# Will this change to a Trainium2 kernel pass its check?

The kernel runs 3 model parts in a row (pythia1b, helium, granmoe) on the 8 cores of one Trainium2 chip. It is written with Tile and Bass and kept as a source tree under src/, which a build step joins into one file. The check builds it, runs it in the instruction-level simulator with the race detector on, and compares the outputs with a reference. The source before the change passes.

## The change

~~~diff
--- a/src/common/order.py
+++ b/src/common/order.py
@@ -10,10 +10,14 @@
         inst.then_inc(self.sem, by)
         self.n += by
         return self, self.n
+def flat(marks):
+    for mark in marks:
+        if isinstance(mark, list):
+            yield from flat(mark)
+        elif mark is not None:
+            yield mark
 def wait(engine, *marks):
-    for mark in marks:
-        if mark is None:
-            continue
+    for mark in flat(marks):
         count, value = mark
         if value > count.entry and value > count.seen.get(engine, 0):
             engine.wait_ge(count.sem, value - count.entry)
@@ -39,8 +43,9 @@
     def __exit__(self, *exc):
         if exc[0] is None:
             for bank in self.banks.values():
-                if bank.free is not None and bank.free[1] > bank.free[0].entry:
-                    self.frees(bank.free, bank.tensor)
+                for mark in flat([bank.free]):
+                    if mark[1] > mark[0].entry:
+                        self.frees(mark, bank.tensor)
             for count, value, t in self.last.values():
                 self.done.setdefault((count.sem, value - count.entry), []).append(t[:])
             for count in self.k.counts:
--- a/src/common/rows.py
+++ b/src/common/rows.py
@@ -10,12 +10,17 @@
     there = evacuate.copy(k, nc.vector, bank, done, out, src)
     s.frees(done, *(own[j] for j in which))
     s.frees(there, rows)
-def send(k, dst, src, cols=slice(0, 256)):
-    k.x.send_home(dst[:, :, :, :], lambda r: [(dst[:, t, r, cols], src[:, t, 0, cols]) for t in range(2)])
+def send(k, dst, src):
+    k.x.send_home(dst[:, :, :, :], lambda r: [(dst[:, t, r, :], src[:, t, 0, :]) for t in range(2)])
 def send_tiles(k, rows):
     k.x.send_home(rows[:], lambda r: [(rows[:, t, j, r], rows[:, t, j, 0]) for t in range(2) for j in range(2)])
 def store(k, engines, stores):
     for _ in k.x.at_home(*engines):
         for queue, rows, out in stores:
-            queue.dma_start(out=out.rearrange("(t p) n -> p t n", p=Q), in_=rows)
+            if len(rows.shape) == 3 and len(out.shape) == 2:
+                out = out.rearrange("(t p) n -> p t n", p=Q)
+            queue.dma_start(out=out, in_=rows)
+def halves(queues, tensors, out):
+    tiles = out.rearrange("(t p) (r j f) -> t p r j f", p=Q, j=2, f=P)
+    return [(queues[t], rows[:, t], tiles[t, :, :, j]) for j, rows in enumerate(tensors) for t in range(2)]
 
--- a/src/granmoe/norm.py
+++ b/src/granmoe/norm.py
@@ -1,26 +1,12 @@
 from src.common import rms, setup
 from src.common.names import ACT, ALU
-from src.common.order import wait
 from src.granmoe.config import EPS, K, ROWS
-from src.helium.config import LAST
 def rows(k, s):
-    nc, p, he = k.nc, k.gr, k.he
+    nc, p = k.nc, k.gr
     nc.scalar.preload_act_table(ACT.Sqrt)
-    bank = k.banks.next(s)
-    wait(nc.tensor, bank.free)
-    out = bank.f[:, 0:K * ROWS]
-    for r in range(8):
-        nc.tensor.matmul(out, lhsT=k.use(k.ident)[:], rhs=he.last_recv[:, r, :, :], start=r == 0, stop=False, skip_group_check=True)
-    for j in range(2):
-        inst = nc.tensor.matmul(out.rearrange("p (r j t) -> p r j t", r=4, j=2)[:, :, j, :], lhsT=k.ident[:], rhs=k.py.y[j][:, 0:4, LAST], start=False, stop=j == 1, skip_group_check=True)
-    done = k.pe.up(inst)
-    wait(nc.vector, done)
-    bank.free = there = k.dve.up(nc.vector.tensor_copy(out=p.y1[:], in_=out))
-    wait(nc.scalar, there)
     squared = k.act.up(nc.scalar.activation(out=p.sq[:], in_=p.y1[:], func=ACT.Square))
     gain = setup.columns(k, "granmoe_g_a", K).unsqueeze(2).to_broadcast([128, K, ROWS])
-    h = k.dve.up(nc.vector.tensor_tensor(out=p.h[:], in0=p.y1[:], in1=gain, op=ALU.mult), after=there)
-    s.frees(done, he.last_recv, *k.py.y)
+    h = k.dve.up(nc.vector.tensor_tensor(out=p.h[:], in0=p.y1[:], in1=gain, op=ALU.mult))
     s.frees(h, p.y1, p.h)
     s.frees(squared, p.y1)
     return h, squared
--- a/src/granmoe/plan.py
+++ b/src/granmoe/plan.py
@@ -13,7 +13,7 @@
         self.keys = [a("hm", 3072 * j, f"g_keys{j}", [P, 24, 64], BF, (8, 9)) for j in range(3)]
         self.v = [a("att", 5376 + 3072 * j, f"g_v{j}", [P, 24, 64], BF, (5, 10)) for j in range(3)]
         self.kt = a("early", 0, "g_kt", [P, PAIRS, KEYS], BF, (9, 10))
-        self.y1 = a("early", 14336, "g_y1", [P, K, ROWS], BF, (10, 11))
+        self.y1 = a("small", 0, "g_y1", [P, K, ROWS], BF, (0, 11))
         self.sq = a("early", 14720, "g_sq", [P, K, ROWS], BF, (10, 10))
         self.h = a("early", 15104, "g_h", [P, K, ROWS], BF, (10, 10))
         self.root = a("early", 15488, "g_root", [P, ROWS], F32, (10, 10))
--- a/src/granmoe/project.py
+++ b/src/granmoe/project.py
@@ -37,7 +37,7 @@
         src = bank.f[r, 2 * ROWS:3 * ROWS].rearrange("p (b d) -> p b d", d=2)[:, :, d]
         marks.append(count.up(copy(out=p.kt[r, :, 320], in_=src)))
         s.frees(marks[-1], p.qb, p.kt)
-    bank.free = marks[1]
+    bank.free = marks
     s.frees(done, p.rot, p.qkv)
     s.frees(vdone, p.qkv)
     s.frees(vbank.free, p.vn)
--- a/src/helium/down.py
+++ b/src/helium/down.py
@@ -1,17 +1,14 @@
-from src.common import evacuate, matmul
+from src.common import matmul
 from src.common.names import ALU, P
 from src.common.order import wait
-from src.helium.config import FF, LAST, ROWS
+from src.helium.config import FF, ROWS
 def tile(k, s, d):
     nc, p = k.nc, k.he
     bank = k.banks.next(s)
     pairs = [(p.w_down[f // 2][0:n, f % 2, d * P:(d + 1) * P], p.hid[f][0:n]) for f, n in enumerate(FF)]
-    done = ready = matmul.group(k, bank, bank.f[:, 0:ROWS], pairs)
-    if d < 8:
-        ready = evacuate.copy(k, nc.scalar, bank, done, p.last[:, d, :], bank.f[:, LAST])
-        s.frees(ready, p.last)
+    done = matmul.group(k, bank, bank.f[:, 0:ROWS], pairs)
     row, part = k.py.y[d % 2], p.part[d // 8]
-    wait(nc.vector, ready)
+    wait(nc.vector, done)
     bank.free = k.dve.up(nc.vector.scalar_tensor_tensor(out=part[:, d % 8, :], in0=row[:, d // 2, :], scalar=0.125, in1=bank.f[:, 0:ROWS], op0=ALU.mult, op1=ALU.add))
     s.frees(bank.free, part, row)
     return done
--- a/src/helium/plan.py
+++ b/src/helium/plan.py
@@ -18,8 +18,6 @@
         self.hid = [a("hid", 384 * f, f"h_hid{f}", [P, ROWS], BF, (8, 9)) for f in range(len(FF))]
         self.part = [a("part", 6144 + 3072 * j, f"h_part{j}", [P, 8, ROWS], BF, (9, 10)) for j in range(2)]
         self.recv = [a("late", 3072 * j, f"h_recv{j}", [P, 8, ROWS], BF, (9, 11)) for j in range(2)]
-        self.last = a("small", 11520, "last_part", [P, 8, 24], BF, (9, 10))
-        self.last_recv = a("small", 0, "last_recv", [P, 8, 8, 24], BF, (0, 10))
         self.own = [a("small", 7680 + 384 * j, f"h_own{j}", [P, ROWS], BF, (10, 11)) for j in range(2)]
         self.rows = a("mlp", 8192, "h_rows", [96, 2, 2, 8, P], BF, (10, 11))
 
--- a/src/pythia1b/plan.py
+++ b/src/pythia1b/plan.py
@@ -36,6 +36,6 @@
         self.y = [a("late", 6144 + 3072 * j, f"y{j}", [P, 8, HALF], BF, (0, 10)) for j in range(2)]
         self.own = [[a("small", 6144 + 768 * (1 - h) + 384 * j, f"own{h}{j}", [P, HALF], BF, (5, 11)) for j in range(2)] for h in range(2)]
         self.acc = a("small", 9472, "acc", [P, HALF], F32, (6, 6))
-        self.rows = [a("mlp", 16384, "rows0", [Q, 2, 8, 256], BF, (10, 11)), a("small", 8448, "rows1", [Q, 2, 1, 256], BF, (6, 11))]
+        self.rows = [[a("mlp", 16384 + 4096 * j, f"rows0{j}", [Q, 2, 8, P], BF, (10, 11)) for j in range(2)], a("small", 8448, "rows1", [Q, 2, 1, 256], BF, (6, 11))]
         self.late_rows = k.nc.dram_tensor("late_rows", [Q, 2, 8, 256], BF)
 
--- a/src/schedule.py
+++ b/src/schedule.py
@@ -7,6 +7,7 @@
 from src.granmoe import rotation, scores as granmoe_scores
 from src.granmoe.plan import Plan as GranmoePlan
 from src.helium import down as helium_down, fold as helium_fold, gate, load as helium_load, norm as helium_norm
+from src.helium.config import LAST
 from src.helium.plan import Plan as HeliumPlan
 from src.pythia1b import down, fold, load, mix, norm, project, scores, tables, up
 from src.pythia1b.config import EARLY, LATE
@@ -16,7 +17,7 @@
     k = Kernel(tc, ins, outs)
     setup.place(k)
     k.py, k.he, k.gr = PythiaPlan(k), HeliumPlan(k), GranmoePlan(k)
-    targets = [*k.py.recv[LATE], *k.py.recv[EARLY], *k.py.y, k.he.last_recv, *k.he.recv, k.gr.recv, k.he.rows, k.py.rows[EARLY]]
+    targets = [*k.py.recv[LATE], *k.py.recv[EARLY], *k.py.y, k.gr.y1, *k.he.recv, k.gr.recv, k.he.rows, *k.py.rows[EARLY]]
     with tc.manual_schedule():
         k.nc.gpsimd.memset(k.gr.recv[:], 0.0)
         k.x = Exchange(k, [t[:] for t in targets] + [k.py.late_rows[:, :, :, :]], 17)
@@ -104,7 +105,6 @@
     with Section(k) as s:
         down.tiles(k, s, EARLY, EVEN[5:6])
         helium_down.tiles(k, s, range(8))
-    k.x.send(k.he.last_recv[:], k.he.last[:], repeat="R p d t -> S p R d t")
     k.x.scatter_parts(k.he.recv[0][:], k.he.part[0][:])
     with Section(k) as s:
         helium_down.tiles(k, s, range(8, 16))
@@ -113,50 +113,49 @@
 def granmoe(k):
     p, he = k.py, k.he
     with Section(k) as s:
-        down.tiles(k, s, EARLY, EVEN[6:])
+        down.tiles(k, s, EARLY, EVEN[6:7])
+        helium_fold.tile(k, s, 0)
+        down.tiles(k, s, EARLY, EVEN[7:])
+    k.x.send(k.gr.y1[:], he.own[0][:, LAST], repeat="R p t -> S p R t")
+    k.x.scatter_parts(p.recv[EARLY][0][:], p.part[EARLY][0][:])
     out = k.outs[0]
     rows.store(k, [ENG.SP], [(k.nc.sync, p.rows[LATE][:, :, 0], out[192:384, 0:256]),
                             (k.nc.sync, p.late_rows[:, :, 1:8].rearrange("p t r f -> p t (r f)"), out[192:384, 256:])])
     with Section(k) as s:
+        down.tiles(k, s, EARLY, ODD[:4])
+        h, squared = granmoe_norm.rows(k, s)
+        root = granmoe_norm.root(k, s, squared)
+        there = granmoe_project.emit(k, s, h, root)
+        down.tiles(k, s, EARLY, ODD[4:5])
+        new, _ = granmoe_project.turn(k, s, there)
+        down.tiles(k, s, EARLY, ODD[5:])
         helium_fold.arrived(k, s)
-    k.x.scatter_parts(p.recv[EARLY][0][:], p.part[EARLY][0][:])
+    k.x.scatter_parts(p.recv[EARLY][1][:], p.part[EARLY][1][:])
     with Section(k) as s:
         keys.pairs(k, s, range(12))
-        down.tiles(k, s, EARLY, ODD[:5])
-        folded = [helium_fold.tile(k, s, j) for j in range(2)]
-        h, squared = granmoe_norm.rows(k, s)
-        down.tiles(k, s, EARLY, ODD[5:6])
-        root = granmoe_norm.root(k, s, squared)
-        there = granmoe_project.emit(k, s, h, root)
-        rows.turn(k, s, he.own, (0, 1), he.rows, he.rows[:, :, :, 0], *folded)
-        down.tiles(k, s, EARLY, ODD[6:7])
+        there = granmoe_scores.emit(k, s)
+        folded = helium_fold.tile(k, s, 1)
+        rows.turn(k, s, he.own, (0, 1), he.rows, he.rows[:, :, :, 0], folded)
     rows.send_tiles(k, he.rows)
     with Section(k) as s:
-        new, _ = granmoe_project.turn(k, s, there)
-        down.tiles(k, s, EARLY, ODD[7:8])
-    k.x.scatter_parts(p.recv[EARLY][1][:], p.part[EARLY][1][:])
-    with Section(k) as s:
-        there = granmoe_scores.emit(k, s)
         folded = fold.tile(k, s, EARLY, 0)
-        warm.fill(k, s, 10)
         there = granmoe_mix.turn(k, s, there)
-        rows.turn(k, s, p.own[EARLY], (0,), p.rows[EARLY], p.rows[EARLY][:, :, 0, 0:128], folded)
-    rows.send(k, p.rows[EARLY], p.rows[EARLY], slice(0, 128))
+        rows.turn(k, s, p.own[EARLY], (0,), p.rows[EARLY][0], p.rows[EARLY][0][:, :, 0], folded)
+    rows.send(k, p.rows[EARLY][0], p.rows[EARLY][0])
     with Section(k) as s:
         there = granmoe_mix.values(k, s, there, new)
-        warm.fill(k, s, 5)
+        folded = fold.tile(k, s, EARLY, 1)
         output.project(k, s, there)
     output.send(k)
+    with Section(k) as s:
+        rows.turn(k, s, p.own[EARLY], (1,), p.rows[EARLY][1], p.rows[EARLY][1][:, :, 0], folded)
+    rows.send(k, p.rows[EARLY][1], p.rows[EARLY][1])
 def ends(k):
     p = k.py
     with Section(k) as s:
-        folded = fold.tile(k, s, EARLY, 1)
-        rows.turn(k, s, p.own[EARLY], (1,), p.rows[EARLY], p.rows[EARLY][:, :, 0, 128:256], folded)
-    rows.send(k, p.rows[EARLY], p.rows[EARLY], slice(128, 256))
-    with Section(k) as s:
-        warm.fill(k, s, 16)
+        warm.fill(k, s, 24)
         output.finish(k, s)
     k.nc.scalar.dma_start(out=k.outs[2][:, :], in_=k.gr.rows[:])
     rows.store(k, [ENG.SP], [(k.nc.sync, k.he.rows[:].rearrange("p t j r f -> p t (j r f)"), k.outs[1][:, :]),
-                            (k.nc.sync, p.rows[EARLY][:].rearrange("p t r f -> p t (r f)"), k.outs[0][0:192, :])])
+                            *rows.halves([k.nc.sync] * 2, p.rows[EARLY], k.outs[0][0:192, :])])
 
~~~

## Review

The change moves the granmoe norm input from last_recv to a received y1 tile, and alters bank.free, flat marks and the send order. What do the first lines of src/schedule.py show of the order of sections and sends before the changed function?

~~~text
$ cat -n src/schedule.py | sed -n '1,80p'
1	from src.common import rows, setup, warm
2	from src.common.exchange import Exchange
3	from src.common.kernel import Kernel
4	from src.common.names import ACT, ENG
5	from src.common.order import Section, wait
6	from src.granmoe import keys, load as granmoe_load, mix as granmoe_mix, norm as granmoe_norm, output, project as granmoe_project
7	from src.granmoe import rotation, scores as granmoe_scores
8	from src.granmoe.plan import Plan as GranmoePlan
9	from src.helium import down as helium_down, fold as helium_fold, gate, load as helium_load, norm as helium_norm
10	from src.helium.plan import Plan as HeliumPlan
11	from src.pythia1b import down, fold, load, mix, norm, project, scores, tables, up
12	from src.pythia1b.config import EARLY, LATE
13	from src.pythia1b.plan import Plan as PythiaPlan
14	EVEN, ODD = range(0, 16, 2), range(1, 16, 2)
15	def run(tc, ins, outs):
16	    k = Kernel(tc, ins, outs)
17	    setup.place(k)
18	    k.py, k.he, k.gr = PythiaPlan(k), HeliumPlan(k), GranmoePlan(k)
19	    targets = [*k.py.recv[LATE], *k.py.recv[EARLY], *k.py.y, k.he.last_recv, *k.he.recv, k.gr.recv, k.he.rows, k.py.rows[EARLY]]
20	    with tc.manual_schedule():
21	        k.nc.gpsimd.memset(k.gr.recv[:], 0.0)
22	        k.x = Exchange(k, [t[:] for t in targets] + [k.py.late_rows[:, :, :, :]], 17)
23	        first_rows(k)
24	        attention_and_late_rows(k)
25	        late_exchange(k)
26	        helium(k)
27	        granmoe(k)
28	        ends(k)
29	        k.x.close()
30	    k.arena.close()
31	def first_rows(k):
32	    weights = load.weights(k)
33	    setup.early(k)
34	    with Section(k) as s:
35	        load.rows(k, s)
36	        k.nc.scalar.preload_act_table(ACT.Sqrt)
37	        k.stream.batch(s, k.small[0], k.vectors[0].loads(), k.nc.scalar)
38	        k.stream.batch(s, k.small[1], k.vectors[1].loads(), k.nc.sync)
39	        k.stream.run(s, weights[:8])
40	        k.stream.batch(s, k.small[5], load.angles(k) + granmoe_load.angles(k), k.nc.sync)
41	        k.stream.run(s, weights[8:])
42	        norm.emit(k, s)
43	    load.residual(k)
44	    project.emit(k)
45	    rotation.emit(k)
46	def attention_and_late_rows(k):
47	    p = k.py
48	    with Section(k) as s:
49	        k.stream.run(s, helium_load.gate_up(k, 0))
50	        scores.emit(k, s)
51	        up.tiles(k, s, LATE, (0, 1, 2))
52	        mix.turn(k, s, LATE)
53	        up.tiles(k, s, LATE, (3,))
54	        mix.values(k, s, LATE)
55	        up.tiles(k, s, LATE, (4,))
56	        mix.turn(k, s, EARLY)
57	        up.tiles(k, s, LATE, (5,))
58	        mix.values(k, s, EARLY)
59	        up.tiles(k, s, LATE, (6, 7))
60	        s.frees(k.mark["scores"], p.q, p.k)
61	    with Section(k) as s:
62	        tables.residual(k, s)
63	    for j, which in enumerate((EVEN, ODD)):
64	        with Section(k) as s:
65	            down.tiles(k, s, LATE, which)
66	        k.x.scatter_parts(p.recv[LATE][j][:], p.part[LATE][j][:])
67	def late_exchange(k):
68	    p = k.py
69	    with Section(k) as s:
70	        up.tiles(k, s, EARLY, (0,))
71	        wait(k.nc.vector, k.mark["hid", EARLY, 0])
72	        fold.tile_on_dve(k, s, LATE, 0)
73	        up.tiles(k, s, EARLY, (1, 2, 3, 4))
74	    k.x.gather_tiles(p.y[0][:], p.own[LATE][0][:])
75	    with Section(k) as s:
76	        fold.tile(k, s, LATE, 1)
77	    k.x.gather_tiles(p.y[1][:], p.own[LATE][1][:])
78	    with Section(k) as s:
79	        up.tiles(k, s, EARLY, (5, 6))
80	        wait(k.nc.sync, k.mark["hid", EARLY, 6])
~~~

What do the remaining lines of src/schedule.py show of the old sends, scatters and section contents in granmoe and ends?

~~~text
$ cat -n src/schedule.py | sed -n '81,160p'
81	        k.stream.run(s, helium_load.gate_up(k, 1))
82	        up.tiles(k, s, EARLY, (7,))
83	        rows.turn(k, s, p.own[LATE], (0, 1), p.rows[LATE], p.rows[LATE][:, :, 0])
84	    rows.send(k, p.late_rows, p.rows[LATE])
85	def helium(k):
86	    with Section(k) as s:
87	        k.nc.scalar.preload_act_table(ACT.Sqrt)
88	        gains = helium_norm.gains(k, s)
89	        down.tiles(k, s, EARLY, EVEN[:5], k.nc.scalar)
90	        total = helium_norm.squares(k, s)
91	        first = [gate.first_products(k, s, gains), *(gate.products(k, s, f) for f in (1, 2))]
92	        root = helium_norm.root(k, s, total)
93	        for f, made in enumerate(first):
94	            gate.finish(k, s, f, *made, root)
95	        gate.tiles(k, s, (3,), root)
96	    with Section(k) as s:
97	        gate.tiles(k, s, (4, 5, 6), root)
98	        keys.pad(k, s)
99	        k.stream.run(s, helium_load.down(k))
100	        k.stream.run(s, granmoe_load.output(k))
101	        k.stream.run(s, granmoe_load.cache(k, "k"))
102	        k.stream.run(s, granmoe_load.projections(k))
103	        k.stream.run(s, granmoe_load.cache(k, "v"))
104	    with Section(k) as s:
105	        down.tiles(k, s, EARLY, EVEN[5:6])
106	        helium_down.tiles(k, s, range(8))
107	    k.x.send(k.he.last_recv[:], k.he.last[:], repeat="R p d t -> S p R d t")
108	    k.x.scatter_parts(k.he.recv[0][:], k.he.part[0][:])
109	    with Section(k) as s:
110	        helium_down.tiles(k, s, range(8, 16))
111	        output.zeros(k, s)
112	    k.x.scatter_parts(k.he.recv[1][:], k.he.part[1][:])
113	def granmoe(k):
114	    p, he = k.py, k.he
115	    with Section(k) as s:
116	        down.tiles(k, s, EARLY, EVEN[6:])
117	    out = k.outs[0]
118	    rows.store(k, [ENG.SP], [(k.nc.sync, p.rows[LATE][:, :, 0], out[192:384, 0:256]),
119	                            (k.nc.sync, p.late_rows[:, :, 1:8].rearrange("p t r f -> p t (r f)"), out[192:384, 256:])])
120	    with Section(k) as s:
121	        helium_fold.arrived(k, s)
122	    k.x.scatter_parts(p.recv[EARLY][0][:], p.part[EARLY][0][:])
123	    with Section(k) as s:
124	        keys.pairs(k, s, range(12))
125	        down.tiles(k, s, EARLY, ODD[:5])
126	        folded = [helium_fold.tile(k, s, j) for j in range(2)]
127	        h, squared = granmoe_norm.rows(k, s)
128	        down.tiles(k, s, EARLY, ODD[5:6])
129	        root = granmoe_norm.root(k, s, squared)
130	        there = granmoe_project.emit(k, s, h, root)
131	        rows.turn(k, s, he.own, (0, 1), he.rows, he.rows[:, :, :, 0], *folded)
132	        down.tiles(k, s, EARLY, ODD[6:7])
133	    rows.send_tiles(k, he.rows)
134	    with Section(k) as s:
135	        new, _ = granmoe_project.turn(k, s, there)
136	        down.tiles(k, s, EARLY, ODD[7:8])
137	    k.x.scatter_parts(p.recv[EARLY][1][:], p.part[EARLY][1][:])
138	    with Section(k) as s:
139	        there = granmoe_scores.emit(k, s)
140	        folded = fold.tile(k, s, EARLY, 0)
141	        warm.fill(k, s, 10)
142	        there = granmoe_mix.turn(k, s, there)
143	        rows.turn(k, s, p.own[EARLY], (0,), p.rows[EARLY], p.rows[EARLY][:, :, 0, 0:128], folded)
144	    rows.send(k, p.rows[EARLY], p.rows[EARLY], slice(0, 128))
145	    with Section(k) as s:
146	        there = granmoe_mix.values(k, s, there, new)
147	        warm.fill(k, s, 5)
148	        output.project(k, s, there)
149	    output.send(k)
150	def ends(k):
151	    p = k.py
152	    with Section(k) as s:
153	        folded = fold.tile(k, s, EARLY, 1)
154	        rows.turn(k, s, p.own[EARLY], (1,), p.rows[EARLY], p.rows[EARLY][:, :, 0, 128:256], folded)
155	    rows.send(k, p.rows[EARLY], p.rows[EARLY], slice(128, 256))
156	    with Section(k) as s:
157	        warm.fill(k, s, 16)
158	        output.finish(k, s)
159	    k.nc.scalar.dma_start(out=k.outs[2][:, :], in_=k.gr.rows[:])
160	    rows.store(k, [ENG.SP], [(k.nc.sync, k.he.rows[:].rearrange("p t j r f -> p t (j r f)"), k.outs[1][:, :]),
~~~

What do the lines of src/common/order.py show of Section, frees, last, done and the count marks that the change rewrites?

~~~text
$ cat -n src/common/order.py | sed -n '1,75p'
1	class Count:
2	    def __init__(self, tc, name):
3	        self.name, self.sem = name, tc.alloc_semaphore(name)
4	        self.n = 0
5	        self.entry = 0
6	        self.seen = {}
7	    def up(self, inst, after=None, by=1):
8	        if after is not None and after[1] > after[0].entry:
9	            inst.wait_op(after[0].sem, after[1] - after[0].entry, "sem-ge")
10	        inst.then_inc(self.sem, by)
11	        self.n += by
12	        return self, self.n
13	def wait(engine, *marks):
14	    for mark in marks:
15	        if mark is None:
16	            continue
17	        count, value = mark
18	        if value > count.entry and value > count.seen.get(engine, 0):
19	            engine.wait_ge(count.sem, value - count.entry)
20	            count.seen[engine] = value
21	class Section:
22	    def __init__(self, k):
23	        self.k, self.done, self.last, self.constants = k, {}, {}, {}
24	    def __enter__(self):
25	        for count in self.k.counts:
26	            count.entry = count.n
27	            count.seen = {}
28	        self.guard = self.k.tc.tile_critical(done=self.done)
29	        self.guard.__enter__()
30	        self.banks = {}
31	        self.k.section = self
32	        return self
33	    def frees(self, mark, *tensors):
34	        count, value = mark
35	        assert value > count.entry, "a mark from before this section"
36	        for t in tensors:
37	            before = self.last.get((t.name, count.name))
38	            self.last[t.name, count.name] = (count, max(value, before[1] if before else 0), t)
39	    def __exit__(self, *exc):
40	        if exc[0] is None:
41	            for bank in self.banks.values():
42	                if bank.free is not None and bank.free[1] > bank.free[0].entry:
43	                    self.frees(bank.free, bank.tensor)
44	            for count, value, t in self.last.values():
45	                self.done.setdefault((count.sem, value - count.entry), []).append(t[:])
46	            for count in self.k.counts:
47	                if count.n > count.entry:
48	                    self.done.setdefault((count.sem, count.n - count.entry), [])
49	            if self.done:
50	                self.done[next(iter(self.done))].extend(t[:] for t in self.constants.values())
51	            self.k.section = None
52	        return self.guard.__exit__(*exc)
~~~

The y1 placement at small offset 0 is new in the change. The plan files place tiles by region, offset and phase pair. Which other tiles over src lie in small?

~~~text
$ grep -rnE '"small"|arena|class Arena' src
src/schedule.py:30:    k.arena.close()
src/common/arena.py:6:    "small": 12288,
src/common/arena.py:15:class Arena:
src/common/arena.py:19:        self.guard = nc.sbuf_tensor("arena", [128, sum(REGIONS.values())], mybir.dt.uint8)
src/common/setup.py:6:    place = k.arena.place
src/common/vectors.py:8:        place = k.arena.place
src/common/kernel.py:2:from src.common.arena import Arena
src/common/kernel.py:9:        self.arena = Arena(tc.nc)
src/pythia1b/plan.py:5:        a = k.arena.place
src/pythia1b/plan.py:37:        self.own = [[a("small", 6144 + 768 * (1 - h) + 384 * j, f"own{h}{j}", [P, HALF], BF, (5, 11)) for j in range(2)] for h in range(2)]
src/pythia1b/plan.py:38:        self.acc = a("small", 9472, "acc", [P, HALF], F32, (6, 6))
src/pythia1b/plan.py:39:        self.rows = [a("mlp", 16384, "rows0", [Q, 2, 8, 256], BF, (10, 11)), a("small", 8448, "rows1", [Q, 2, 1, 256], BF, (6, 11))]
src/granmoe/plan.py:5:        a = k.arena.place
src/granmoe/plan.py:29:        self.recv = a("small", 3072, "g_recv", [P, 8, 192], BF, (0, 11))
src/build.py:3:The modules import each other as usual, by full path: "from src.common.arena import place", "from src.common import arena".
src/helium/plan.py:5:        a = k.arena.place
src/helium/plan.py:14:        self.acc = a("small", 9472, "h_acc", [P, 2, ROWS], F32, (8, 8))
src/helium/plan.py:15:        self.sums = a("small", 11008, "h_sums", [P, ROWS], BF, (8, 8))
src/helium/plan.py:16:        self.seen = a("small", 9472, "h_seen", [1, 16], BF, (10, 10))
src/helium/plan.py:21:        self.last = a("small", 11520, "last_part", [P, 8, 24], BF, (9, 10))
src/helium/plan.py:22:        self.last_recv = a("small", 0, "last_recv", [P, 8, 8, 24], BF, (0, 10))
src/helium/plan.py:23:        self.own = [a("small", 7680 + 384 * j, f"h_own{j}", [P, ROWS], BF, (10, 11)) for j in range(2)]
~~~

The grep shows the small region holds no tile in bytes 0 to 383 once last_recv is gone, and free is read as one mark or list in wait and Section exit. In the changed source keys.pairs and granmoe_scores.emit share a section. What does src/granmoe/keys.py show of the writes to kt and the marks that it leaves?

~~~text
$ cat -n src/granmoe/keys.py | sed -n '1,45p'
1	from src.common import evacuate
2	from src.common.names import P
3	from src.common.order import wait
4	from src.granmoe.config import TILES
5	def pair(k, s, i):
6	    nc, p = k.nc, k.gr
7	    bank = k.banks.next(s)
8	    wait(nc.tensor, bank.free)
9	    for j, n in TILES:
10	        src = p.keys[j][:, 2 * i:2 * i + 2, :].rearrange("p b e -> p (b e)")
11	        inst = nc.tensor.matmul(bank.f[:, P * j:P * j + n], lhsT=src, rhs=k.use(k.ident)[:, 0:n], start=True, stop=True)
12	    done = k.pe.up(inst)
13	    there = evacuate.copy(k, nc.scalar if i % 2 else nc.vector, bank, done, p.kt[:, i, 0:320], bank.f[:, 0:320])
14	    s.frees(done, *p.keys)
15	    s.frees(there, p.kt)
16	def pad(k, s):
17	    t = k.gr.keys[2]
18	    s.frees(k.pool.up(k.nc.gpsimd.memset(t[64:128], 0.0)), t)
19	def pairs(k, s, which):
20	    for i in which:
21	        pair(k, s, i)
~~~

What does src/granmoe/scores.py show of its waits before the reads of kt and qb in the same section?

~~~text
$ cat -n src/granmoe/scores.py | sed -n '1,40p'
1	from src.common import matmul, softmax
2	from src.granmoe.config import KEYS, PAIRS
3	def emit(k, s, *marks):
4	    p = k.gr
5	    bank = k.banks.next(s)
6	    out = bank.f[0:48, 0:KEYS]
7	    done = matmul.group(k, bank, out, [(p.qb[:, 48 * i:48 * i + 48], p.kt[:, i, :]) for i in range(PAIRS)], *marks)
8	    there = softmax.rows(k, bank, done, out, p.p[:], p.soft)
9	    s.frees(done, p.qb, p.kt)
10	    s.frees(there, p.p, p.soft)
11	    return there
~~~

What does src/common/banks.py show of the rotation and of the tensors behind the banks?

~~~text
$ cat -n src/common/banks.py | sed -n '1,30p'
1	from src.common.names import BF, F32, P
2	class Bank:
3	    def __init__(self, nc, i):
4	        self.tensor = nc.alloc_psum_tensor(f"bank{i}", [P, 512], F32)
5	        self.f = self.tensor[:]
6	        self.b = self.tensor[:].bitcast(BF)
7	        self.free = None
8	class Banks:
9	    def __init__(self, nc):
10	        self.ring = [Bank(nc, i) for i in range(8)]
11	        self.turn = 0
12	    def next(self, section):
13	        bank = self.ring[self.turn % 8]
14	        self.turn += 1
15	        section.banks[bank.tensor.name] = bank
16	        return bank
~~~

keys.py writes kt on the scalar and vector engines, and scores.emit receives no mark from src/schedule.py. What does src/common/matmul.py show of the waits of group?

~~~text
$ cat -n src/common/matmul.py | sed -n '1,20p'
1	from src.common.order import wait
2	def group(k, bank, out, pairs, *marks):
3	    nc = k.nc
4	    wait(nc.tensor, bank.free, *marks)
5	    last = len(pairs) - 1
6	    for i, (left, right) in enumerate(pairs):
7	        inst = nc.tensor.matmul(out, lhsT=left, rhs=right, start=i == 0, stop=i == last)
8	    return k.pe.up(inst)
~~~

Whether the body of a section gets automatic waits decides the kt hazard. Which documentation lines say what tile_critical does with instructions inside it and at its boundary?

~~~text
$ grep -rnE 'tile_critical|critical section' docs
(library or docs, not printed)
~~~

The bank rotation and PAIRS bound the waits on the kt copies that scores.emit gets. What values do PAIRS, K and ROWS take in the config files?

~~~text
$ grep -rnE '^(PAIRS|K|ROWS|KEYS|LAST|TILES|HALF|EARLY)\b|^[A-Z_, ]+ = ' src
src/main.py:2:SPLIT = ("core_a", "core_b", "hbm")
src/schedule.py:14:EVEN, ODD = range(0, 16, 2), range(1, 16, 2)
src/common/arena.py:3:REGIONS = {
src/common/stream.py:2:LANES = 8
src/common/names.py:2:BF = mybir.dt.bfloat16
src/common/names.py:4:ACT = mybir.ActivationFunctionType
src/common/names.py:5:ALU = mybir.AluOpType
src/common/names.py:6:AX = mybir.AxisListType
src/common/names.py:7:ENG = mybir.EngineType
src/common/names.py:8:CORES = 8
src/common/names.py:9:P = 128
src/common/setup.py:4:EPS = (1e-6, 1e-5)
src/common/rows.py:3:Q = 96
src/common/vectors.py:3:FIRST = [("pythia1b_g_a", 16), ("pythia1b_b_a", 16), ("pythia1b_g_m", 16), ("pythia1b_b_m", 16)]
src/common/vectors.py:4:SECOND = [("pythia1b_b_q", 2), ("pythia1b_b_k", 2), ("pythia1b_b_v", 2), ("pythia1b_b_up", 8), ("pythia1b_b_o", 2),
src/common/exchange.py:4:ALL = [list(range(CORES))]
src/common/exchange.py:5:ARMS = 128
src/pythia1b/config.py:1:ROWS, K = 384, 16
src/pythia1b/config.py:2:HALF = 192
src/pythia1b/config.py:3:LATE, EARLY = 1, 0
src/pythia1b/config.py:4:Q = 96
src/pythia1b/config.py:5:EPS = 1e-5
src/pythia1b/config.py:6:HEAD_TILES, FF_TILES = 2, 8
src/pythia1b/config.py:7:TURNED = 64
src/pythia1b/config.py:8:SCALE = 0.0625
src/granmoe/mix.py:5:TILES = [(0, 128), (1, 128), (2, 65)]
src/granmoe/config.py:1:ROWS, K = 24, 8
src/granmoe/config.py:2:PAIRS = 12
src/granmoe/config.py:3:KEYS = 321
src/granmoe/config.py:4:TILES = [(0, 128), (1, 128), (2, 64)]
src/granmoe/config.py:5:EPS = 1e-6
src/granmoe/config.py:6:SCALE = 0.125
src/granmoe/config.py:7:RESIDUAL = 0.22
src/build.py:13:SRC = Path(__file__).resolve().parent
src/build.py:14:NAME = (SRC / "NAME").read_text().strip()
src/build.py:15:FUNCS = (ast.FunctionDef, ast.AsyncFunctionDef, ast.Lambda)
src/build.py:16:COMPS = (ast.ListComp, ast.SetComp, ast.DictComp, ast.GeneratorExp)
src/build.py:155:LOADED = {}
src/helium/config.py:1:ROWS, K = 192, 16
src/helium/config.py:2:FF = [128] * 6 + [112]
(44 lines in all)
~~~

matmul.group waits for bank.free and passed marks alone, and the Tile page leaves the order among a section body's own instructions to the kernel. PAIRS is 12. keys.pair takes its mark from evacuate.copy. What does src/common/evacuate.py show of the engine counts that a copy on nc.scalar or nc.vector raises?

~~~text
$ cat -n src/common/evacuate.py | sed -n '1,30p'
1	from src.common.names import ACT, ALU
2	from src.common.order import wait
3	def copy(k, engine, bank, ready, out, in_):
4	    wait(engine, ready)
5	    if engine is k.nc.scalar:
6	        bank.free = k.act.up(engine.copy(out=out, in_=in_))
7	    else:
8	        bank.free = k.dve.up(engine.tensor_copy(out=out, in_=in_))
9	    return bank.free
10	def add_column(k, engine, bank, ready, out, in_, column):
11	    wait(engine, ready)
12	    if engine is k.nc.scalar:
13	        bank.free = k.act.up(engine.activation(out=out, in_=in_, func=ACT.Identity, bias=column, scale=1.0))
14	    else:
15	        bank.free = k.dve.up(engine.tensor_scalar_add(out, in_, column))
16	    return bank.free
17	def add_tensor(k, bank, ready, out, in_, other, column=None):
18	    nc = k.nc
19	    wait(nc.vector, ready)
20	    if column is None:
21	        inst = nc.vector.tensor_tensor(out=out, in0=in_, in1=other, op=ALU.add)
22	    else:
23	        inst = nc.vector.scalar_tensor_tensor(out=out, in0=in_, scalar=column, in1=other, op0=ALU.add, op1=ALU.add)
24	    bank.free = k.dve.up(inst)
25	    return bank.free
26	def add_then_scale(k, bank, ready, out, in_, column, factor):
27	    wait(k.nc.vector, ready)
28	    bank.free = k.dve.up(k.nc.vector.tensor_scalar(out=out, in0=in_, scalar1=column, scalar2=factor, op0=ALU.add, op1=ALU.mult))
29	    return bank.free
~~~

The grep over docs pointed to programming-models/02-tile.md line 118 for the raw body of a section. What do the lines around it say of waits between the instructions of one section body?

~~~text
$ cat -n docs/trainium-docs/programming-models/02-tile.md | sed -n '114,165p'
(library or docs, not printed)
~~~

By the Tile page, the instructions of one section body get no waits from Tile on each other. Hazard: kt[:, 5] to kt[:, 11] read without a wait. Still open: recv arrivals on peers. Does the check report an unordered access to kt?

## Verdict

1. The change puts keys.pairs(range(12)) and granmoe_scores.emit(k, s), without a mark, into one Section. In src/schedule.py lines 123-124 and 138-139 they lie in separate sections, so Tile ordered the kt reads after the kt writes at the section's edge.
2. Tile puts no wait between two instructions of the same section body. keys.py line 13 writes kt[:, i, 0:320] on nc.scalar for odd i and nc.vector for even i; scores.py line 7 reads kt for all 12 pairs on PE. matmul.py line 4 waits for bank.free and marks, and there are no marks.
3. banks.py has 8 banks. The scores bank is the 13th taken, that of pair 4, so PE waits for pair 4's vector copy; pairs 8 to 11 waited for pairs 0 to 3. Copies of pairs 5 to 11 have no PE wait. This fires.
4. Closed: y1 takes 24*8*2 = 384 bytes at small 0; the small grep shows g_recv from 3072 and no other tile there once last_recv is gone. A list in bank.free is flattened in wait and in Section exit.
5. Open, weighed as minor: remote arrival of recv[EARLY][0] before arrived. The kt race decides.

Forecast: data race.

## The check

~~~text
tile_stack_pythia1b_helium_granmoe.py: 49 modules, 1374 lines
E   concourse.bass_interp.WorkerRaceCondition: Worker process crashed during simulation: 1 (exit code 1), 2 (exit code 1), 3 (exit code 1), 4 (exit code 1), 5 (exit code 1), 6 (exit code 1), 7 (exit code 1), 8 (exit code 1)
E   Worker 1 raised bass_rust.RaceCondition: Single-core race (core 0)
E   READ(timed_kernel/g_kt_224) without proper synchronization with prior op WRITE(timed_kernel/g_kt_224) which is Activation instruction #84, but this READ is only synchronized with Activation instructions through #83.
E   Prior Instruction I-2586 : ACT TensorCopy wait:S[pe]>=120 out=[dt.bfloat16@timed_kernel/g_kt_224_set+1605:[[3852, 128], [1, 320]]] in=[dt.float32@bank7_set:[[512, 128], [1, 320]]]  update:S[act]++1 layer=timed_kernel
E   Current Instruction I-2627 :  PE Matmult out=[dt.float32@bank6_set:[[512, 48], [1, 321]]] in=[dt.bfloat16@timed_kernel/g_kt_224_set+1605:[[3852, 128], [1, 321]], dt.bfloat16@timed_kernel/g_qb_230_set+240:[[624, 128], [1, 48]]] start_tensor_calc=False stop_tensor_calc=False tile_size=(128, 64) tile_position=(0, 0)  layer=timed_kernel
E   Prior WRITE AP: PhysicalAccessPattern(ap=[[3852, 128], [1, 320]], offset=1605, dtype=dt.bfloat16, dynamic_ap_info=None, memref='timed_kernel/g_kt_224', memsetref='timed_kernel/g_kt_224_set', shape_register=None, bass_ap=None)
E   Current READ AP: PhysicalAccessPattern(ap=[[3852, 128], [1, 321]], offset=1605, dtype=dt.bfloat16, dynamic_ap_info=None, memref='timed_kernel/g_kt_224', memsetref='timed_kernel/g_kt_224_set', shape_register=None, bass_ap=None)
E   Shadow view of prior WRITE:1448
E   Shadow view of current READ:1480
E   Prior Instruction Traceback:
E     File "test_sim_stack_pythia1b_helium_granmoe.py", line 1161, in test_tile_stack_pythia1b_helium_granmoe
E       _rtest()
E     File "test_sim_stack_pythia1b_helium_granmoe.py", line 867, in test_tile_stack_pythia1b_helium_granmoe
E       _ret = tile_stack_pythia1b_helium_granmoe_kernel(tc, ins, outs)
E     File "src/main.py:15, in tile_stack_pythia1b_helium_granmoe_kernel
E       schedule__run(tc, ins, outs)
E     File "src/schedule.py:28, in schedule__run
E       schedule__granmoe(k)
E     File "src/schedule.py:135, in schedule__granmoe
E       granmoe_keys__pairs(k, s, range(12))
E     File "src/granmoe/keys.py:21, in granmoe_keys__pairs
E       granmoe_keys__pair(k, s, i)
E     File "src/granmoe/keys.py:13, in granmoe_keys__pair
E       there = common_evacuate__copy(k, nc.scalar if i % 2 else nc.vector, bank, done, p.kt[:, i, 0:320], bank.f[:, 0:320])
E     File "src/common/evacuate.py:6, in common_evacuate__copy
E       bank.free = k.act.up(engine.copy(out=out, in_=in_))
E   Current Instruction Traceback:
E     File "test_sim_stack_pythia1b_helium_granmoe.py", line 1161, in test_tile_stack_pythia1b_helium_granmoe
E       _rtest()
E     File "test_sim_stack_pythia1b_helium_granmoe.py", line 867, in test_tile_stack_pythia1b_helium_granmoe
E       _ret = tile_stack_pythia1b_helium_granmoe_kernel(tc, ins, outs)
E     File "src/main.py:15, in tile_stack_pythia1b_helium_granmoe_kernel
E       schedule__run(tc, ins, outs)
E     File "src/schedule.py:28, in schedule__run
E       schedule__granmoe(k)
E     File "src/schedule.py:136, in schedule__granmoe
E       there = granmoe_scores__emit(k, s)
E     File "src/granmoe/scores.py:7, in granmoe_scores__emit
E       done = common_matmul__group(k, bank, out, [(p.qb[:, 48 * i:48 * i + 48], p.kt[:, i, :]) for i in range(granmoe_config__PAIRS)], *marks)
E     File "src/common/matmul.py:7, in common_matmul__group
E       inst = nc.tensor.matmul(out, lhsT=left, rhs=right, start=i == 0, stop=i == last)
E   caused by RuntimeError: in instruction I-2627: OpDebugInfo(OpDebugInfoData { op_name: None, tensorizer_id: None, filename: Some("tile_stack_pythia1b_helium_granmoe.py"), lineno: Some(612), bass_funcname: Some("common_matmul__group"), kernel_name: Some("test_tile_stack_pythia1b_helium_granmoe:timed_kernel"), 
E   (The other workers' errors are in this exception's `raised`, and on stderr.)
1 failed
~~~

## Finding the cause

The run named kt written by Activation #84 and read by PE that is synchronized through #83, as forecast. What does src/schedule.py now show of the section with keys.pairs and granmoe_scores.emit and of the sections after it?

~~~text
$ cat -n src/schedule.py | sed -n '112,165p'
112	    k.x.scatter_parts(k.he.recv[1][:], k.he.part[1][:])
113	def granmoe(k):
114	    p, he = k.py, k.he
115	    with Section(k) as s:
116	        down.tiles(k, s, EARLY, EVEN[6:7])
117	        helium_fold.tile(k, s, 0)
118	        down.tiles(k, s, EARLY, EVEN[7:])
119	    k.x.send(k.gr.y1[:], he.own[0][:, LAST], repeat="R p t -> S p R t")
120	    k.x.scatter_parts(p.recv[EARLY][0][:], p.part[EARLY][0][:])
121	    out = k.outs[0]
122	    rows.store(k, [ENG.SP], [(k.nc.sync, p.rows[LATE][:, :, 0], out[192:384, 0:256]),
123	                            (k.nc.sync, p.late_rows[:, :, 1:8].rearrange("p t r f -> p t (r f)"), out[192:384, 256:])])
124	    with Section(k) as s:
125	        down.tiles(k, s, EARLY, ODD[:4])
126	        h, squared = granmoe_norm.rows(k, s)
127	        root = granmoe_norm.root(k, s, squared)
128	        there = granmoe_project.emit(k, s, h, root)
129	        down.tiles(k, s, EARLY, ODD[4:5])
130	        new, _ = granmoe_project.turn(k, s, there)
131	        down.tiles(k, s, EARLY, ODD[5:])
132	        helium_fold.arrived(k, s)
133	    k.x.scatter_parts(p.recv[EARLY][1][:], p.part[EARLY][1][:])
134	    with Section(k) as s:
135	        keys.pairs(k, s, range(12))
136	        there = granmoe_scores.emit(k, s)
137	        folded = helium_fold.tile(k, s, 1)
138	        rows.turn(k, s, he.own, (0, 1), he.rows, he.rows[:, :, :, 0], folded)
139	    rows.send_tiles(k, he.rows)
140	    with Section(k) as s:
141	        folded = fold.tile(k, s, EARLY, 0)
142	        there = granmoe_mix.turn(k, s, there)
143	        rows.turn(k, s, p.own[EARLY], (0,), p.rows[EARLY][0], p.rows[EARLY][0][:, :, 0], folded)
144	    rows.send(k, p.rows[EARLY][0], p.rows[EARLY][0])
145	    with Section(k) as s:
146	        there = granmoe_mix.values(k, s, there, new)
147	        folded = fold.tile(k, s, EARLY, 1)
148	        output.project(k, s, there)
149	    output.send(k)
150	    with Section(k) as s:
151	        rows.turn(k, s, p.own[EARLY], (1,), p.rows[EARLY][1], p.rows[EARLY][1][:, :, 0], folded)
152	    rows.send(k, p.rows[EARLY][1], p.rows[EARLY][1])
153	def ends(k):
154	    p = k.py
155	    with Section(k) as s:
156	        warm.fill(k, s, 24)
157	        output.finish(k, s)
158	    k.nc.scalar.dma_start(out=k.outs[2][:, :], in_=k.gr.rows[:])
159	    rows.store(k, [ENG.SP], [(k.nc.sync, k.he.rows[:].rearrange("p t j r f -> p t (j r f)"), k.outs[1][:, :]),
160	                            *rows.halves([k.nc.sync] * 2, p.rows[EARLY], k.outs[0][0:192, :])])
~~~

After the kt read, mix.turn now lies in a later section than scores.emit. What does src/granmoe/mix.py show of its waits, frees and banks?

~~~text
$ cat -n src/granmoe/mix.py | sed -n '1,40p'
1	from src.common import evacuate, transpose
2	from src.common.names import P
3	from src.common.order import wait
4	from src.granmoe.config import PAIRS
5	TILES = [(0, 128), (1, 128), (2, 65)]
6	def turn(k, s, there):
7	    nc, p = k.nc, k.gr
8	    bank = k.banks.next(s)
9	    pairs = [(bank.b[0:n, 48 * j:48 * j + 48], p.p[:, P * j:P * j + n]) for j, n in TILES]
10	    done = transpose.into(k, bank, pairs, 48, there)
11	    evacuate.copy(k, nc.vector, bank, done, p.pt[:, 0:2, :], bank.b[:, 0:96])
12	    there = evacuate.copy(k, nc.vector, bank, done, p.pt[0:65, 2, :], bank.b[0:65, 96:144])
13	    s.frees(done, p.p)
14	    s.frees(there, p.pt)
15	    return there
16	def values(k, s, there, new):
17	    nc, p = k.nc, k.gr
18	    bank = k.banks.next(s)
19	    wait(nc.tensor, bank.free, there, new)
20	    for i in range(PAIRS):
21	        for j, n in TILES:
22	            v = p.v[j][0:n, 2 * i:2 * i + 2, :].rearrange("p b e -> p (b e)")
23	            inst = nc.tensor.matmul(bank.f[:, 4 * i:4 * i + 4], lhsT=v, rhs=p.pt[0:n, j, 4 * i:4 * i + 4], start=j == 0, stop=j == 2)
24	    done = k.pe.up(inst)
25	    wait(nc.vector, done, k.mark["mix0"])
26	    for d in range(2):
27	        r = slice(64 * d, 64 * d + 64)
28	        src = bank.f[r, 0:48].rearrange("p (i d g) -> p g i d", d=2, g=2)[:, :, :, d]
29	        there = k.dve.up(nc.vector.tensor_copy(out=p.mix[r].rearrange("p g (i d) -> p g i d", d=2)[:, :, :, d], in_=src))
30	    bank.free = there
31	    s.frees(done, p.pt, *p.v)
32	    s.frees(there, p.mix)
33	    return there
~~~

One possible cure is to hand the marks of the kt copies to scores.emit. Which lines over src call keys.pairs, keys.pair or granmoe_scores.emit?

~~~text
$ grep -rnE 'keys\.pairs|pair\(k|granmoe_scores' src
src/schedule.py:7:from src.granmoe import rotation, scores as granmoe_scores
src/schedule.py:135:        keys.pairs(k, s, range(12))
src/schedule.py:136:        there = granmoe_scores.emit(k, s)
src/granmoe/keys.py:5:def pair(k, s, i):
src/granmoe/keys.py:21:        pair(k, s, i)
~~~

The EARLY fold tile 1 is now folded in one section and turned in a later one. What does src/pythia1b/fold.py show of the tiles that it frees?

~~~text
$ cat -n src/pythia1b/fold.py | sed -n '1,35p'
1	from src.common import evacuate, fold
2	from src.common.names import ALU
3	from src.pythia1b.config import HALF, columns
4	def tile_on_dve(k, s, half, j):
5	    nc, p = k.nc, k.py
6	    recv, out = p.recv[half][j], p.own[half][j]
7	    done = fold.parts_on_dve(k, s, p.acc, [recv[:, r, :] for r in range(8)])
8	    there = k.dve.up(nc.vector.scalar_tensor_tensor(out=out[:], in0=p.acc[:], scalar=p.bias[:, j:j + 1], in1=p.xct[:, j, columns(half)], op0=ALU.add, op1=ALU.add))
9	    s.frees(done, recv)
10	    s.frees(there, out, p.acc, p.bias, p.xct)
11	def tile(k, s, half, j):
12	    p = k.py
13	    bank = k.banks.next(s)
14	    recv, out = p.recv[half][j], p.own[half][j]
15	    done = fold.parts(k, bank, bank.f[:, 0:HALF], [recv[:, r, :] for r in range(8)])
16	    there = evacuate.add_tensor(k, bank, done, out[:], bank.f[:, 0:HALF], p.xct[:, j, columns(half)], p.bias[:, j:j + 1])
17	    s.frees(done, recv)
18	    s.frees(there, out, p.bias, p.xct)
19	    return there
~~~

The grep shows one caller of keys.pairs and one of granmoe_scores.emit, both in src/schedule.py. The cure hands the last two kt marks, one for DVE and one for Activation, to scores.emit. Does the kernel pass with it?

The race detector names kt: PE Matmult I-2627, from src/granmoe/scores.py line 7, reads at offset 1605 = 5 * 321, which is pair 5, while Activation #84, the copy of src/granmoe/keys.py line 13, writes it; PE is synchronized through Activation #83. src/schedule.py lines 135-136 now trace keys.pairs and granmoe_scores.emit in one section, where Tile does not order the body's own instructions against each other. In matmul.py line 4 the scores matmuls get bank.free as their one mark: with 8 banks the thirteenth is that of pair 4, so the DVE copies of pairs 6, 8, 10 and the Activation copies of pairs 5, 7, 9, 11 stand without a PE wait. Before the change the section edge ordered them. The moved granmoe_scores.emit line of the change, still without marks, set this off.

~~~diff
--- a/src/granmoe/keys.py
+++ b/src/granmoe/keys.py
@@ -13,10 +13,13 @@
     there = evacuate.copy(k, nc.scalar if i % 2 else nc.vector, bank, done, p.kt[:, i, 0:320], bank.f[:, 0:320])
     s.frees(done, *p.keys)
     s.frees(there, p.kt)
+    return there
 def pad(k, s):
     t = k.gr.keys[2]
     s.frees(k.pool.up(k.nc.gpsimd.memset(t[64:128], 0.0)), t)
 def pairs(k, s, which):
+    marks = []
     for i in which:
-        pair(k, s, i)
+        marks.append(pair(k, s, i))
+    return marks[-2:]
 
--- a/src/schedule.py
+++ b/src/schedule.py
@@ -132,8 +132,8 @@
         helium_fold.arrived(k, s)
     k.x.scatter_parts(p.recv[EARLY][1][:], p.part[EARLY][1][:])
     with Section(k) as s:
-        keys.pairs(k, s, range(12))
-        there = granmoe_scores.emit(k, s)
+        turned = keys.pairs(k, s, range(12))
+        there = granmoe_scores.emit(k, s, turned)
         folded = helium_fold.tile(k, s, 1)
         rows.turn(k, s, he.own, (0, 1), he.rows, he.rows[:, :, :, 0], folded)
     rows.send_tiles(k, he.rows)
~~~

The kernel likely passes: PE waits for the DVE mark of pair 10 and the Activation mark of pair 11 before the scores matmuls, and each count covers the earlier copies on its engine. A second hazard elsewhere, such as a remote arrival, stays possible because the run stopped at this race.

~~~text
tile_stack_pythia1b_helium_granmoe.py: 49 modules, 1377 lines
Relative error of output 0 in the simulator: 4.121e-03
Relative error of output 1 in the simulator: 4.930e-03
Relative error of output 2 in the simulator: 5.031e-03
1 passed
~~~

The fix was run again with one part left out at a time (lines of the changed kernel):
- src/granmoe/keys.py:16: needed; without it: E   concourse.bass_interp.WorkerRaceCondition: Worker process crashed during simulation: 1 (exit code 1), 2 (exit code 1), 3 (exit code 1), 4 (exit code 1), 5 (exit code 1), 6 (exit code 1), 7 (exit c
- src/granmoe/keys.py:20: needed; without it: E   NameError: name 'marks' is not defined
- src/granmoe/keys.py:21: needed; without it: E   concourse.bass_interp.WorkerRaceCondition: Worker process crashed during simulation: 1 (exit code 1), 2 (exit code 1), 3 (exit code 1), 4 (exit code 1), 5 (exit code 1), 6 (exit code 1), 7 (exit c
- src/schedule.py:135: needed; without it: E   concourse.bass_interp.WorkerRaceCondition: Worker process crashed during simulation: 1 (exit code 1), 2 (exit code 1), 3 (exit code 1), 4 (exit code 1), 5 (exit code 1), 6 (exit code 1), 7 (exit c

## Why

The changed src/schedule.py traces keys.pairs and granmoe_scores.emit in one Section, a tile_critical body whose inner order 02-tile.md leaves to the kernel. src/granmoe/keys.py line 13 copies odd pairs into kt on nc.scalar, even pairs on nc.vector; for the PE matmuls reading kt, src/common/matmul.py line 4 gets bank.free as its one mark, pair 4's copy. The run raised RaceCondition at pair 5: PE was synchronized with Activation through #83, the write was #84. With the marks of pairs 10 and 11 passed, the kernel passed; without the return added at src/granmoe/keys.py:16, a WorkerRaceCondition came back. No run passes one engine's mark alone.

In these runs the kt reads raced with a copy of their own section when no copy marks were passed, and held with a section edge between or with both engines' last marks.

Read before the verdict: src/schedule.py:1-80, src/schedule.py:81-160, src/common/order.py:1-75, src/granmoe/keys.py:1-45, src/granmoe/scores.py:1-40, src/common/banks.py:1-30, src/common/matmul.py:1-20, src/common/evacuate.py:1-30, docs/trainium-docs/programming-models/02-tile.md:114-165.
